# Will this change to a Trainium2 kernel pass its check?

The kernel runs 3 model parts in a row (qwen306, citri, f5) on the 8 cores of one Trainium2 chip. It is written with Tile and Bass and kept as a source tree under src/, which a build step joins into one file. The check builds it, runs it in the instruction-level simulator with the race detector on, and compares the outputs with a reference. The source before the change passes.

## The change

~~~diff
--- a/src/common/exchange.py
+++ b/src/common/exchange.py
@@ -43,6 +43,13 @@
             inc = way["dma_engine_mask"].bit_count()
         for got, (out, _) in zip(self.cc.sems[sem:], moves):
             self.cc.wait_inc(got, inc, acquire=[out])
+    def to_each(self, out, *moves, sem=0):
+        for arm, rank, route in self.arms():
+            for to, src in moves:
+                self.cc.remote_dma(out[:, rank], src, remote_sem=self.cc.sems[sem], **route(to))
+            peers = [logical_to_physical_core_id(arm.logical - rank + r, arm.node_id_4) for r in range(8)]
+            inc = sum(route(rank, frm=p)["dma_engine_mask"].bit_count() for p in peers)
+        self.cc.wait_inc(self.cc.sems[sem], inc, acquire=[out])
     def enter_zero(self, *outs):
         for _, rank, _ in self.arms():
             if not rank:
--- a/src/f5/attention.py
+++ b/src/f5/attention.py
@@ -86,7 +86,7 @@
 class Columns:
     def __init__(self, k, s):
         self.k, self.s, self.f = k, s, k.f
-        self.score, self.peak, self.turned, self.row, self.less, self.exp, self.mixed, self.scaled, self.back, self.out = ({} for _ in range(10))
+        self.score, self.peak, self.turned, self.row, self.less, self.exp, self.mixed, self.scaled = ({} for _ in range(8))
         self.even = lambda i: 2 + 2 * (i % 2)
     def scores(self, i):
         nc, f, s = self.k.nc, self.f, self.s
@@ -131,23 +131,16 @@
     def values(self, i, ready):
         nc, f, s = self.k.nc, self.f, self.s
         bank = self.k.arena.bank(6 + i % 2)[:, 0:130].rearrange("p (h n) -> p h n", h=2)
-        s.pe.need(self.exp[i], ready, self.out.get(i - 2))
+        s.pe.need(self.exp[i], ready, self.scaled.get(i - 2))
         for h in range(2):
             for kt in range(QT):
                 m = nc.tensor.matmul(bank[:, h, :], cols(f["probT"][:, i % 2, 512 * h : 512 * h + 512], kt), f["V"][:, kt, h, 0:65], start=kt == 0, stop=kt == QT - 1)
         self.mixed[i] = s.pe(m)
         rinv = f["rinv"][:, 2 * i : 2 * i + 2]
-        s.dve.need(self.mixed[i], self.back.get(i - 2))
+        s.dve.need(self.mixed[i])
         m = s.dve(nc.vector.reciprocal(out=rinv, in_=bank[:, :, 64]))
         s.dve.need(m)
-        self.scaled[i] = s.dve(nc.vector.tensor_tensor(out=f["mix"][:, i % 2, :].rearrange("p (h n) -> p h n", h=2), in0=bank[:, :, 0:64], in1=rinv.unsqueeze(2).to_broadcast([128, 2, 64]), op=ALU.mult))
-    def collect(self, i):
-        nc, f, s = self.k.nc, self.f, self.s
-        bank = self.k.arena.bank16(6 + i % 2)[:, 512:640]
-        s.pe.need(self.scaled[i])
-        self.back[i] = s.pe(turn_blocks(s, bank, [f["mix"][:, i % 2, :]]))
-        s.act.need(self.back[i])
-        self.out[i] = s.act(nc.scalar.copy(f["mS"][:, 2 * i : 2 * i + 2, :].rearrange("p s t -> p (s t)"), bank))
+        self.scaled[i] = s.dve(nc.vector.tensor_tensor(out=f[f"mix{i}"][:].rearrange("p (h n) -> p h n", h=2), in0=bank[:, :, 0:64], in1=rinv.unsqueeze(2).to_broadcast([128, 2, 64]), op=ALU.mult))
     def bring(self):
         nc, f, s, bank = self.k.nc, self.f, self.s, self.k.arena.bank16(5)
         s.act.need(s.pe(turn_blocks(s, bank, [cols(f["qb"][:, 2, :], i) for i in range(QT)])))
@@ -169,24 +162,20 @@
             if i + 2 < QT:
                 self.scores(i + 2)
             self.exponent(i)
-            if i > 1:
-                self.collect(i - 2)
             if i:
                 self.values(i - 1, ready)
         last = QT - 1
         self.values(last, ready)
-        self.collect(last - 1)
-        self.collect(last)
         s.ends_at(self.less[last], f["qkT"], f["row"], k.consts.ones)
         s.ends_at(self.turned[last], f["peak"])
         s.ends_at(self.mixed[last], f["V"], f["probT"])
-        s.ends_at(self.scaled[last], f["rinv"])
-        s.ends_at(self.back[last], f["mix"], k.consts.ident)
+        s.ends_at(self.scaled[last], f["rinv"], k.arena.psum[3])
+        s.ends_at(self.turned[last], k.consts.ident)
+        for i in range(QT):
+            s.ends_at(self.scaled[i], f[f"mix{i}"])
         s.ends_at(self.peak[last, 1], k.arena.psum[0])
         s.ends_at(self.exp[last - 1], k.arena.psum[1])
         s.ends_at(self.exp[last], k.arena.psum[2])
-        s.ends_at(self.out[last], k.arena.psum[3], f["mS"])
-        return self.out[last]
 def attention(k):
     with Section(k, "f5_attention") as s:
         Columns(k, s).run()
--- a/src/f5/mlp.py
+++ b/src/f5/mlp.py
@@ -24,12 +24,19 @@
     nc.scalar.preload_act_table(ACT.Gelu_apprx_tanh)
     s.dve(nc.vector.tensor_copy(f["h2"][:, :, 64:65], f["mod"][:, 8 * SHIFT_M : 8 * SHIFT_M + 8].unsqueeze(2)))
     warm(k, s, WARM["mix"], 5)
+    mix = []
+    for who, copy, half, bank in ((s.act, nc.scalar.copy, HALVES[0], 4), (s.dve, nc.vector.tensor_copy, HALVES[1], 7)):
+        wide = ar.bank16(bank)[:, 0:256]
+        turned = s.pe(turn_blocks(s, wide, [f["mR"][:, r, :] for r in range(half.start, half.stop)]))
+        who.need(turned)
+        mix += [who(copy(f["mA"][:, half, :], wide.rearrange("p (r t) -> p r t", t=64)))] * 4
+    s.ends_at(turned, f["mR"])
     s.pe.need(*[x for _, x in wo])
     x16 = []
     for g in range(4):
         bank, pair = ar.bank(g), range(2 * g, 2 * g + 2)
         for i in pair:
-            m = chain(s, cols(bank, i % 2, 64), [(cols(blocks(wo[r // 4][0].t, 4)[:, r % 4, :], i), f["mA"][:, r, :]) for r in range(KT)])
+            m = chain(s, cols(bank, i % 2, 64), [(cols(blocks(wo[r // 4][0].t, 4)[:, r % 4, :], i), f["mA"][:, r, :]) for r in range(KT)], mix)
             if i == 0:
                 s.sp.need(s.pe(m))
                 k.stream.pump(s, "fdown3")
--- a/src/f5/plan.py
+++ b/src/f5/plan.py
@@ -1,5 +1,5 @@
 from src.common.arena import BF16, F32, P
-from src.f5.config import SENDS, WIDE
+from src.f5.config import OWN, QT, SENDS, WIDE
 KEPT = {
     "turn": (5504, [P, P], BF16),
     "cosT": (6144, [P, 512], BF16),
@@ -35,12 +35,12 @@
     "V": (65536, [P, 4, 2, 66], BF16),
     "dg": (70912, [P, 64], F32),
     "row": (20480, [P, 2, 128], BF16),
-    "mix": (20992, [P, 2, 128], BF16),
+    **{f"mix{i}": (19456 + 256 * i, [P, 128], BF16) for i in range(QT)},
     "peak": (21504, [P, 8], BF16),
     "rinv": (21536, [P, 8], F32),
     "probT": (8192, [P, 2, 1024], BF16),
-    "mS": (12288, [P, 8, 64], BF16),
-    "mA": (13312, [P, 8, 64], BF16),
+    "mR": (12288, [OWN, 8, 128], BF16),
+    "mA": (14336, [P, 8, OWN], BF16),
     "x2": (17408, [P, 8, 64], F32),
     "h2": (61440, [P, 8, 66], BF16),
     "bup": (60928, [P, 16], F32),
--- a/src/schedule.py
+++ b/src/schedule.py
@@ -78,12 +78,12 @@
         x.gather_each(entry[1], sem=2, wait=True)
 def f5(k):
     f, q, rows = k.f, k.q, citri_output.rows(k)
-    with exchange(k, f["mA"][:], q["partRL"][:], *others(rows), sems=3) as x:
+    with exchange(k, f["mR"][:], q["partRL"][:], *others(rows), sems=3) as x:
         x.to_partner((q["partRL"][:], q["partSL"][:]), sem=1)
         x.to_zero(rows, sem=2)
         f5_attention.qkv(k)
         f5_attention.attention(k)
-        x.all_to_all([(f["mA"][:], f["mS"][:])], "R p S t -> S p R t")
+        x.to_each(f["mR"][:], *((to, f[f"mix{to // 2}"][64 * (to % 2) : 64 * (to % 2) + 64, :]) for to in range(8)))
     late.finish(k)
     moves = [qwen_output.rows(k, "B"), *([(f[f"y2all{i}"][:], f[f"y2all{i}"][:, 0])] for i in range(SENDS))]
     outs = others(*moves)
~~~

## Review

The diff adds to_each in src/common/exchange.py, where each core sends eight blocks to its peers through remote_dma and waits on a single semaphore. In the whole class around that hunk, how do arms, route and the existing all_to_all count increments?

~~~text
$ cat -n src/common/exchange.py | sed -n '1,75p'
1	from contextlib import contextmanager
2	from concourse import mybir
3	from concourse.replica_groups import CoreAddress, get_dma_mask_from_physical, logical_to_physical_core_id
4	ALL = [list(range(8))]
5	class Slots:
6	    def __init__(self, slot, others):
7	        self.slot, self.others = slot, others
8	    @staticmethod
9	    def of(out):
10	        return out if isinstance(out, Slots) else Slots(lambda r: out[:, r], [out[:, 1:]])
11	def others(*moves):
12	    return [ap for move in moves for out, _ in move for ap in Slots.of(out).others]
13	@contextmanager
14	def exchange(k, *outs, stream=None, sems=1):
15	    with k.tc.collective(replica_groups=ALL, shared_outs=list(outs), sems=sems, stream=stream, alternate_barrier_sems=True) as cc:
16	        yield Group(k, cc)
17	class Group:
18	    def __init__(self, k, cc):
19	        self.k, self.cc = k, cc
20	    def all_to_all(self, pairs, pattern, sem=0):
21	        inc = sum(self.cc.remote_dma_broadcast_einops(out, src, remote_sem=self.cc.sems[sem], rearrange=pattern) for out, src in pairs)
22	        self.cc.wait_inc(self.cc.sems[sem], inc, acquire=[out for out, _ in pairs])
23	    def all_gather(self, *moves, sem=0):
24	        inc = sum(self.cc.remote_dma_broadcast_einops(out, src, remote_sem=self.cc.sems[sem], repeat=pattern) for out, src, pattern in moves)
25	        self.cc.wait_inc(self.cc.sems[sem], inc, acquire=[out for out, _, _ in moves])
26	    def gather_each(self, *moves, sem=0, wait=False):
27	        for got, (out, src, pattern) in zip(self.cc.sems[sem:], moves):
28	            inc = self.cc.remote_dma_broadcast_einops(out, src, remote_sem=got, repeat=pattern)
29	            self.cc.wait_inc(got, inc, acquire=[out], block_collective=wait and out is moves[-1][0])
30	    def arms(self):
31	        for arm in self.k.tc.SwitchCoreId([mybir.EngineType.Pool]):
32	            rank, me = arm.logical % 8, arm.pa.phys
33	            def route(to, frm=me, arm=arm, rank=rank):
34	                phys = logical_to_physical_core_id(arm.logical - rank + to, arm.node_id_4)
35	                at = CoreAddress.from_physical(phys)
36	                return dict(pid=at.pnc, routing_id=at.rid, dma_engine_mask=get_dma_mask_from_physical(frm, phys))
37	            yield arm, rank, route
38	    def to_partner(self, *moves, sem=0):
39	        for _, rank, route in self.arms():
40	            way = route(rank ^ 1)
41	            for got, (out, src) in zip(self.cc.sems[sem:], moves):
42	                self.cc.remote_dma(out, src, remote_sem=got, **way)
43	            inc = way["dma_engine_mask"].bit_count()
44	        for got, (out, _) in zip(self.cc.sems[sem:], moves):
45	            self.cc.wait_inc(got, inc, acquire=[out])
46	    def enter_zero(self, *outs):
47	        for _, rank, _ in self.arms():
48	            if not rank:
49	                self.cc.wait_entry_barrier(synchronizes=list(outs))
50	    def to_zero(self, *moves, sem=0, after=None, entered=False):
51	        for arm, rank, route in self.arms():
52	            if not rank and not entered:
53	                self.cc.wait_entry_barrier(synchronizes=others(*moves))
54	            for got, move in zip(self.cc.sems[sem:], moves):
55	                if rank:
56	                    way = route(0)
57	                    sent = {} if after is None else dict(local_sem=self.cc.sems[after])
58	                    for out, src in move:
59	                        self.cc.remote_dma(Slots.of(out).slot(rank), src, remote_sem=got, **way, **sent)
60	                    if sent:
61	                        self.cc.wait_inc(sent["local_sem"], len(move) * way["dma_engine_mask"].bit_count(), acquire_for_writing=[src for _, src in move], block_collective=True)
62	                else:
63	                    peers = [logical_to_physical_core_id(arm.logical + r, arm.node_id_4) for r in range(1, 8)]
64	                    inc = sum(route(0, frm=p)["dma_engine_mask"].bit_count() for p in peers)
65	                    self.cc.wait_inc(got, inc * len(move), acquire=others(move))
~~~

The class shows the counts: to_partner takes the mask's bit count, to_zero sums route(0, frm=p), and to_each would sum over eight peers and wait outside the arms with the last arm's inc. The diff's plan hunk puts mix0 to mix3 in place of mix and mR in place of mS, and moves mA. Which tiles of src/f5/plan.py cover bytes 12288 to 16384 and 19456 to 20480, and with what shapes?

~~~text
$ cat -n src/f5/plan.py | sed -n '1,80p'
1	from src.common.arena import BF16, F32, P
2	from src.f5.config import SENDS, WIDE
3	KEPT = {
4	    "turn": (5504, [P, P], BF16),
5	    "cosT": (6144, [P, 512], BF16),
6	    "sinT": (7168, [P, 512], BF16),
7	}
8	TABLE = {
9	    "cnat": (74240, [P, 2, 4, 32], BF16),
10	    "c32": (66048, [32, 2, 512], BF16),
11	    "spread": (68096, [32, P], BF16),
12	    "th": (16128, [P, 8], F32),
13	    "sc16": (16160, [P, 8], BF16),
14	    "modS": (60992, [P, 6], F32),
15	    "mod": (16192, [P, 48], F32),
16	    "mod1": (61024, [P, 16], F32),
17	    "mb": (61088, [P, 16], F32),
18	    "bias": (61152, [P, 3], F32),
19	    "rs": (61184, [P, 1], F32),
20	    "sh16": (61216, [P, 8], BF16),
21	    "wt": (43008, [P, 384], F32),
22	    "xb": (0, [P, 8, 64], F32),
23	    "cen": (2048, [P, 8, 64], F32),
24	    "nrm": (4096, [P, 8, 64], F32),
25	    "sq": (8192, [P, 8, 64], BF16),
26	    "hS": (9216, [P, 6, 64], BF16),
27	    "rsS": (9984, [P, 64], F32),
28	    "rsA": (2048, [P, 8, 64], F32),
29	    "hA": (53824, [P, 8, 6, 64], BF16),
30	    "qn": (36864, [P, 3, 512], F32),
31	    "qb": (16384, [P, 3, 512], BF16),
32	    "t1": (45056, [P, 2, 512], BF16),
33	    "t2": (47104, [P, 2, 512], BF16),
34	    "qkT": (63488, [P, 2, 512], BF16),
35	    "V": (65536, [P, 4, 2, 66], BF16),
36	    "dg": (70912, [P, 64], F32),
37	    "row": (20480, [P, 2, 128], BF16),
38	    "mix": (20992, [P, 2, 128], BF16),
39	    "peak": (21504, [P, 8], BF16),
40	    "rinv": (21536, [P, 8], F32),
41	    "probT": (8192, [P, 2, 1024], BF16),
42	    "mS": (12288, [P, 8, 64], BF16),
43	    "mA": (13312, [P, 8, 64], BF16),
44	    "x2": (17408, [P, 8, 64], F32),
45	    "h2": (61440, [P, 8, 66], BF16),
46	    "bup": (60928, [P, 16], F32),
47	    "hid": (67840, [P, 16, 64], BF16),
48	    "y2T": (69888, [P, 8, 64], BF16),
49	    "x16": (71168, [P, 8, 64], BF16),
50	    **{f"y2all{i}": (36864 + 16 * WIDE * i, [64, 8, WIDE], BF16) for i in range(SENDS)},
51	}
52	PLACES = {
53	    "fqkv": 0, "fup0": 15360, "fup1": 23552, "fwo0": 31744, "fwo1": 57344, "fup2": 65536, "fup3": 73728,
54	    "fdown0": 81920, "fdown1": 90112, "fdown2": 98304, "fdown3": 106496,
55	}
56	def loads(ins):
57	    def cut(k, a=0, b=None):
58	        return lambda t: t[:].rearrange("p (k n) -> p k n", k=k)[:, :, a:b]
59	    def rows(w):
60	        return w.rearrange("(k p) n -> p k n", p=P)
61	    mod = [(f"fmod{j}", 3072, [(cut(4), rows(ins["f5_w_mod"][512 * j : 512 * (j + 1), :]))]) for j in range(2)]
62	    qkv = ("fqkv", 3072, [(cut(8, 128 * j, 128 * (j + 1)), rows(ins[f"f5_w_{n}"])) for j, n in enumerate("qkv")])
63	    wo = [(f"fwo{j}", 4096, [(cut(4), rows(ins["f5_w_o"][512 * j : 512 * (j + 1), :]))]) for j in range(2)]
64	    up = [(f"fup{j}", 4096, [(cut(8), rows(ins["f5_w_up"][:, 512 * j : 512 * (j + 1)]))]) for j in range(4)]
65	    down = [(f"fdown{j}", 4096, [(cut(4), rows(ins["f5_w_down"][512 * j : 512 * (j + 1), :]))]) for j in range(4)]
66	    return mod, [qkv, *up[:2], *wo, *up[2:], *down]
~~~

The plan shows qb ending at 19456 (16384 plus 3 times 512 times 2), row starting at 20480, and probT ending at 12288, so inside this table mix0 to mix3 fit in the gap. PLACES may use another base, and other tables may reach these bytes. How does src/common/arena.py place tiles, and what are bank, bank16 and psum?

~~~text
$ cat -n src/common/arena.py | sed -n '1,80p'
1	from concourse import mybir
2	BF16, F32 = mybir.dt.bfloat16, mybir.dt.float32
3	P = 128
4	RING = 126 * 1024
5	KEEP = RING
6	WORK = KEEP + 8192
7	TOTAL = 207 * 1024
8	class Arena:
9	    def __init__(self, nc, stack):
10	        self.nc = nc
11	        self.base = (nc.sbuf_base + 31) // 32 * 32
12	        stack.enter_context(nc.sbuf_tensor("arena", [P, TOTAL], mybir.dt.uint8))
13	        self.placed = {}
14	        self.warm = self.at("warm", [P, 512], BF16, KEEP + 4480)
15	        self.psum = [nc.alloc_psum_tensor(f"pair{i}", [P, 1024], F32) for i in range(4)]
16	    def at(self, name, shape, dtype, offset):
17	        size = 4 if dtype == F32 else 2
18	        for n in shape[1:]:
19	            size *= n
20	        assert offset + size <= TOTAL, (name, offset, size)
21	        t = self.nc.alloc_sbuf_tensor_at(name, list(shape), dtype, offset=self.base + offset)
22	        self.placed[name] = t
23	        return t
24	    def plan(self, table, prefix, base=WORK):
25	        return {n: self.at(f"{prefix}_{n}", shape, dtype, base + off) for n, (off, shape, dtype) in table.items()}
26	    def bank(self, i):
27	        return self.psum[i // 2][:, (i % 2) * 512 : (i % 2 + 1) * 512]
28	    def bank16(self, i):
29	        return self.bank(i).bitcast(BF16)
~~~

The arena maps bank i to half of psum[i // 2], so bank 4 lies in psum[2] and bank 7 in psum[3]; the ring and the work area have separate bases. The diff's mlp hunk turns blocks into banks 4 and 7. Who writes those banks around the hunk in src/f5/mlp.py, and which bank does warm touch?

~~~text
$ cat -n src/f5/mlp.py | sed -n '1,78p'
1	from concourse import mybir
2	from src.common.mm import blocks, chain, cols, turn_blocks
3	from src.common.norm import mean_over_width, rstd_diagonal, spread
4	from src.common.order import Section
5	from src.common.warm import warm
6	from src.f5.config import EPS, GATE_A, GATE_M, HT, KT, PARTS, SENDS, SHIFT_M, WARM, WIDE
7	ALU, ACT = mybir.AluOpType, mybir.ActivationFunctionType
8	HALVES = slice(0, 4), slice(4, 8)
9	DOWN, TURN = (2, 3, 4, 5), (0, 1, 6, 7)
10	def mlp(k):
11	    f, c = k.f, k.consts
12	    with Section(k, "f5_mlp") as s:
13	        x16 = project(k, s)
14	        h, sq, xb = centre(k, s, x16)
15	        gelu = up(k, s, h, sq)
16	        s.dve.need(xb)
17	        down(k, s, gelu)
18	        s.ends_at(x16[-1], f["x16"])
19	def gate(f, chunk, i):
20	    return f["mod"][:, 8 * chunk + i : 8 * chunk + i + 1]
21	def project(k, s):
22	    nc, f, ar = k.nc, k.f, k.arena
23	    wo = [k.stream.use(s, f"fwo{j}") for j in range(2)]
24	    nc.scalar.preload_act_table(ACT.Gelu_apprx_tanh)
25	    s.dve(nc.vector.tensor_copy(f["h2"][:, :, 64:65], f["mod"][:, 8 * SHIFT_M : 8 * SHIFT_M + 8].unsqueeze(2)))
26	    warm(k, s, WARM["mix"], 5)
27	    s.pe.need(*[x for _, x in wo])
28	    x16 = []
29	    for g in range(4):
30	        bank, pair = ar.bank(g), range(2 * g, 2 * g + 2)
31	        for i in pair:
32	            m = chain(s, cols(bank, i % 2, 64), [(cols(blocks(wo[r // 4][0].t, 4)[:, r % 4, :], i), f["mA"][:, r, :]) for r in range(KT)])
33	            if i == 0:
34	                s.sp.need(s.pe(m))
35	                k.stream.pump(s, "fdown3")
36	        last = s.pe(m)
37	        s.dve.need(last)
38	        for i in pair:
39	            x2 = s.dve(nc.vector.scalar_tensor_tensor(out=f["x2"][:, i, :], in0=cols(bank, i % 2, 64), scalar=gate(f, GATE_A, i), in1=f["xb"][:, i, :], op0=ALU.mult, op1=ALU.add))
40	        s.act.need(x2)
41	        x16.append(s.act(nc.scalar.copy(f["x16"][:, pair[0] : pair[1] + 1, :], f["x2"][:, pair[0] : pair[1] + 1, :])))
42	    for j in range(2):
43	        k.stream.free(s, f"fwo{j}", last)
44	    s.ends_at(last, f["mA"])
45	    return x16
46	def centre(k, s, x16):
47	    nc, f = k.nc, k.f
48	    acc = k.arena.bank(0)[:, 0:64]
49	    mean = mean_over_width(k, s, acc, [f["x16"][:, i, :] for i in range(KT)], x16)
50	    warm(k, s, WARM["square"], 5)
51	    s.dve.need(mean)
52	    wide = lambda ap: ap.unsqueeze(2).to_broadcast([128, 4, 64])
53	    h, sq = [], []
54	    for a in HALVES:
55	        m = s.dve(nc.vector.scalar_tensor_tensor(out=f["cen"][:, a, :], in0=acc.unsqueeze(1).to_broadcast([128, 4, 64]), scalar=-1.0, in1=f["x2"][:, a, :], op0=ALU.mult, op1=ALU.add))
56	        s.act.need(m)
57	        sq.append(s.act(nc.scalar.activation(f["sq"][:, a, :], f["cen"][:, a, :], ACT.Square)))
58	        s.dve.need(m)
59	        h.append(s.dve(nc.vector.tensor_tensor(out=f["h2"][:, a, 0:64], in0=f["cen"][:, a, :], in1=wide(f["mod1"][:, 8:16][:, a]), op=ALU.mult)))
60	    xb = s.dve(nc.vector.tensor_tensor(out=f["xb"][:], in0=f["x2"][:], in1=f["mb"][:, 8:16].unsqueeze(2).to_broadcast([128, KT, 64]), op=ALU.add))
61	    s.ends_at(h[1], f["mod1"])
62	    s.ends_at(sq[1], f["cen"])
63	    s.ends_at(xb, f["x2"], f["mb"])
64	    return h, sq, xb
65	def up(k, s, h, sq):
66	    nc, f, c, ar = k.nc, k.f, k.consts, k.arena
67	    items = [k.stream.use(s, f"fup{g}") for g in range(4)]
68	    def tiles(g, some, k0=0, k1=KT):
69	        s.pe.need(items[g][1])
70	        for i in some:
71	            pairs = [(cols(blocks(items[g][0].t, KT)[:, kk, :], i), f["h2"][:, kk, 0:65]) for kk in range(k0, k1)]
72	            m = chain(s, cols(ar.bank(4 + g), i, 65), pairs, [h[kk // 4] for kk in range(k0, k1)], first=not k0, more=k1 < KT)
73	        return m
74	    def bias(g):
75	        s.dve.need(done[g])
76	        added, four = ar.bank(4 + g)[:, 0:260].rearrange("p (k n) -> p k n", k=4)[:, :, 64], slice(4 * g, 4 * g + 4)
77	        return s.dve(nc.vector.tensor_tensor(out=f["bup"][:, four], in0=added, in1=c.span("f5_b_up")[:, four], op=ALU.add))
78	    for k0 in (0, 4):
~~~

project calls warm on bank 5 and issues wo chains on banks 0 to 3, so those lines show no writer of banks 4 and 7 before the new blocks; bank 4 is next written in up. Open hazards: PE reading mR before arrival, mix tiles released too early, waits lost. How do Section, need and ends_at in src/common/order.py tie raw instructions to tile waits?

~~~text
$ cat -n src/common/order.py | sed -n '1,80p'
1	from typing import NamedTuple
2	class Mark(NamedTuple):
3	    lane: object
4	    n: int
5	class Lane:
6	    def __init__(self, engine, sem):
7	        self.engine, self.sem, self.n, self.seen = engine, sem, 0, {}
8	    def __call__(self, inst):
9	        inst.then_inc(self.sem, 1)
10	        self.n += 1
11	        return Mark(self, self.n)
12	    def need(self, *marks):
13	        for m in marks:
14	            if m is not None and self.seen.get(m.lane, 0) < m.n:
15	                self.engine.wait_ge(m.lane.sem, m.n)
16	                self.seen[m.lane] = m.n
17	class Section:
18	    def __init__(self, kit, name):
19	        self.kit, self.name, nc = kit, name, kit.nc
20	        self.pe = Lane(nc.tensor, kit.sems["pe"])
21	        self.act = Lane(nc.scalar, kit.sems["act"])
22	        self.dve = Lane(nc.vector, kit.sems["dve"])
23	        self.pool = Lane(nc.gpsimd, kit.sems["pool"])
24	        self.sp = Lane(nc.sync, kit.sems["sp"])
25	        self.dmas, self.ends, self.done = {}, {}, {}
26	    def __enter__(self):
27	        self.guard = self.kit.tc.tile_critical(name=self.name, done=self.done)
28	        self.guard.__enter__()
29	        return self
30	    def dma(self, sem, out, in_, engine=None):
31	        lane = self.dmas.setdefault(id(sem), Lane(None, sem))
32	        (engine or self.kit.nc.sync).dma_start(out=out, in_=in_).then_inc(sem, 16)
33	        lane.n += 16
34	        return Mark(lane, lane.n)
35	    def ends_at(self, mark, *tensors):
36	        for t in tensors:
37	            self.ends[id(t)] = (t, mark)
38	    def __exit__(self, *exc):
39	        if exc[0] is None:
40	            for t, mark in self.ends.values():
41	                self.done.setdefault((mark.lane.sem, mark.n), []).append(t[:])
42	            for lane in (self.pe, self.act, self.dve, self.pool, self.sp, *self.dmas.values()):
43	                if lane.n:
44	                    self.done.setdefault((lane.sem, lane.n), [])
45	        return self.guard.__exit__(*exc)
~~~

Section keeps one end mark per tensor in a dictionary, so the last ends_at call wins, and done lists each tensor under its mark's semaphore and count. The diff moves the marks of ident to turned[last], and of psum[3] and mix0 to mix3 to scaled. In src/f5/attention.py, which banks and which identity readers stand around these marks?

~~~text
$ cat -n src/f5/attention.py | sed -n '86,165p'
86	class Columns:
87	    def __init__(self, k, s):
88	        self.k, self.s, self.f = k, s, k.f
89	        self.score, self.peak, self.turned, self.row, self.less, self.exp, self.mixed, self.scaled, self.back, self.out = ({} for _ in range(10))
90	        self.even = lambda i: 2 + 2 * (i % 2)
91	    def scores(self, i):
92	        nc, f, s = self.k.nc, self.f, self.s
93	        for h in range(2):
94	            rows, bank = slice(64 * h, 64 * h + 64), self.k.arena.bank(h)
95	            s.pe.need(self.peak.get((i - 1, h)))
96	            if i and not h:
97	                warm(self.k, s, WARM["tile"], 0)
98	            self.score[i, h] = s.pe(nc.tensor.matmul(bank, f["qkT"][rows, 0, 128 * i : 128 * i + 128], f["qkT"][rows, 1, :], start=True, stop=True))
99	        for h in range(2):
100	            s.dve.need(self.score[i, h])
101	            u = 2 * i + h
102	            self.peak[i, h] = s.dve(nc.vector.tensor_reduce(out=f["peak"][:, u : u + 1], in_=self.k.arena.bank(h), axis=mybir.AxisListType.X, op=ALU.max, negate=True))
103	    def turn(self, i, free=None):
104	        nc, f, s, bank = self.k.nc, self.f, self.s, self.k.arena.bank(self.even(i))[:, 0:128]
105	        if i < 2:
106	            zero = self.k.arena.warm[:, 0:128]
107	            s.pe.need(free)
108	            s.ends_at(s.pe(nc.tensor.matmul(bank, zero, zero, start=True, stop=True)), self.k.arena.warm)
109	        s.pe.need(self.peak[i, 0], self.peak[i, 1], self.exp.get(i - 2))
110	        for h in range(2):
111	            m = nc.tensor.matmul(bank[64 * h : 64 * h + 1, :], f["peak"][:, 2 * i + h : 2 * i + h + 1], self.k.consts.ident[:], start=True, stop=True)
112	        self.turned[i] = s.pe(m)
113	        s.act.need(self.turned[i], self.less.get(i - 2))
114	        self.row[i] = s.act(nc.scalar.activation(f["row"][0:65, i % 2, :], bank[0:65, :], ACT.Copy, scale=1024.0))
115	    def columns(self, i):
116	        nc, f, s = self.k.nc, self.f, self.s
117	        s.pe.need(self.row[i])
118	        rows, banks = [slice(64 * h, 64 * h + 64) for h in range(2)], [self.k.arena.bank(self.even(i) + h) for h in range(2)]
119	        for h in range(2):
120	            one = slice(64 * h, 64 * h + 1)
121	            nc.tensor.matmul(banks[h], self.k.consts.ones[one, :], f["row"][one, i % 2, :].unsqueeze(1).to_broadcast([1, QT, 128]), start=True, stop=False)
122	        for kt in range(QT):
123	            for h in range(2):
124	                m = nc.tensor.matmul(cols(banks[h], kt), f["qkT"][rows[h], 1, 128 * kt : 128 * kt + 128], f["qkT"][rows[h], 0, 128 * i : 128 * i + 128], start=False, stop=kt == QT - 1)
125	                if kt == QT - 1:
126	                    self.less[i] = s.pe(m)
127	    def exponent(self, i):
128	        s = self.s
129	        s.act.need(self.less[i], self.mixed.get(i - 2))
130	        self.exp[i] = s.act(self.k.nc.scalar.activation(self.f["probT"][:, i % 2, :], self.k.arena.psum[1 + i % 2][:, :], ACT.Exp))
131	    def values(self, i, ready):
132	        nc, f, s = self.k.nc, self.f, self.s
133	        bank = self.k.arena.bank(6 + i % 2)[:, 0:130].rearrange("p (h n) -> p h n", h=2)
134	        s.pe.need(self.exp[i], ready, self.out.get(i - 2))
135	        for h in range(2):
136	            for kt in range(QT):
137	                m = nc.tensor.matmul(bank[:, h, :], cols(f["probT"][:, i % 2, 512 * h : 512 * h + 512], kt), f["V"][:, kt, h, 0:65], start=kt == 0, stop=kt == QT - 1)
138	        self.mixed[i] = s.pe(m)
139	        rinv = f["rinv"][:, 2 * i : 2 * i + 2]
140	        s.dve.need(self.mixed[i], self.back.get(i - 2))
141	        m = s.dve(nc.vector.reciprocal(out=rinv, in_=bank[:, :, 64]))
142	        s.dve.need(m)
143	        self.scaled[i] = s.dve(nc.vector.tensor_tensor(out=f["mix"][:, i % 2, :].rearrange("p (h n) -> p h n", h=2), in0=bank[:, :, 0:64], in1=rinv.unsqueeze(2).to_broadcast([128, 2, 64]), op=ALU.mult))
144	    def collect(self, i):
145	        nc, f, s = self.k.nc, self.f, self.s
146	        bank = self.k.arena.bank16(6 + i % 2)[:, 512:640]
147	        s.pe.need(self.scaled[i])
148	        self.back[i] = s.pe(turn_blocks(s, bank, [f["mix"][:, i % 2, :]]))
149	        s.act.need(self.back[i])
150	        self.out[i] = s.act(nc.scalar.copy(f["mS"][:, 2 * i : 2 * i + 2, :].rearrange("p s t -> p (s t)"), bank))
151	    def bring(self):
152	        nc, f, s, bank = self.k.nc, self.f, self.s, self.k.arena.bank16(5)
153	        s.act.need(s.pe(turn_blocks(s, bank, [cols(f["qb"][:, 2, :], i) for i in range(QT)])))
154	        v = s.act(nc.scalar.copy(f["V"][:, :, :, 0:64], bank[:, 0:512].rearrange("p (i h n) -> p i h n", i=QT, h=2)))
155	        s.ends_at(v, f["qb"])
156	        return v
157	    def run(self):
158	        k, s, f = self.k, self.s, self.f
159	        self.scores(0)
160	        warm(k, s, WARM["fill"], 6)
161	        self.turn(0)
162	        self.scores(1)
163	        ready = self.bring()
164	        warm(k, s, WARM["fill"], 6)
165	        for i in range(QT):
~~~

The identity is read in turn and in bring, both before values(3), and psum[3]'s readers in values are DVE up to scaled[3], so those marks look sound. In mlp the new blocks are 64 partitions of 128 columns instead of 128 by 128. Does turn_blocks in src/common/mm.py cut the identity to 64 rows?

~~~text
$ grep -rnE 'turn_blocks|\bdef |is_transpose|ident\b|f\["(mix|mS|mA)"\]|transpose|OWN\b' src/common/mm.py
1:def chain(s, acc, pairs, ready=None, first=True, more=False):
7:def blocks(t, k):
9:def cols(ap, i, n=128):
11:def turn_blocks(s, bank, sources):
15:        m = s.kit.nc.tensor.transpose(bank[0:rows, at : at + width], x, s.kit.consts.ident[0:width, 0:width])
~~~

turn_blocks takes a square of the identity with side width and writes bank[0:rows, at:at+width], so 64-row blocks appear to fit 256 columns. The open points are to_each's count and sends: a send to the own core, a last arm's inc for all cores, and partitions 64 to 127 landing on 0 to 63. Where are remote_dma, the entry barrier and the mask defined?

~~~text
$ grep -rnE 'def (remote_dma|remote_dma_broadcast\w*|wait_inc|wait_entry_barrier|get_dma_mask_from_physical|collective|_ensure_\w*|tile_critical|SwitchCoreId|_?remote_dma\w*|logical_to_physical_core_id)\b' lib/concourse
(library or docs, not printed)
~~~

That search pointed to remote_dma at lib/concourse/tile.py line 1108, wait_entry_barrier at line 1200 and the mask at lib/concourse/libnrt.py line 702. to_each rests on remote_dma first. What does Tile do for one remote_dma that names no local_sem?

~~~text
$ cat -n lib/concourse/tile.py | sed -n '1108,1187p'
(library or docs, not printed)
~~~

Independently of remote_dma, the count in to_each sums bit counts of masks, one of them for a core to itself, and takes the last arm's value for all cores. The earlier search pointed to the mask function at lib/concourse/libnrt.py line 702. On what does the mask depend, and does it have a case for equal source and destination?

~~~text
$ cat -n lib/concourse/libnrt.py | sed -n '660,738p'
(library or docs, not printed)
~~~

For a send that names no local_sem, Tile picks the completion semaphore that frees the source; the mask lines depend on routing id and SE pair, with no case for equal cores, but the sizes were not shown. Memory stays open: which tiles of other tables lie near 12288 to 15360 or 19456 to 20480, and where is late.finish called?

~~~text
$ grep -rnE '\.plan\(|\.at\(|def finish|f5_mlp\.mlp|late\.|: \((8|9|1[0-5]|19|20)[0-9]{3}, \[' src
src/citri/mix.py:76:            k.late.project(s, "gate", 1, 7)
src/citri/mix.py:77:            k.late.silu(s, 0, 4)
src/citri/mix.py:78:            k.late.product(s, 0, 5)
src/citri/mix.py:79:            k.late.silu(s, 1, 7)
src/citri/mix.py:81:            k.late.project(s, "up", 1, 2)
src/citri/mix.py:122:            k.late.project(s, "gate", 2, 7)
src/citri/mix.py:186:                k.late.product(s, 1, 2)
src/citri/mix.py:187:                k.late.silu(s, 2, 7)
src/citri/plan.py:10:    "pre0": (8576, [P, 4, 92], F32),
src/citri/plan.py:11:    "cen": (10784, [P, 6, 92], F32),
src/citri/plan.py:13:    "pre1": (14112, [P, 4, 92], F32),
src/citri/plan.py:14:    "bias": (15616, [P, 12], F32),
src/citri/plan.py:15:    "mean": (15680, [P, 92], F32),
src/citri/plan.py:16:    "rstd": (10048, [P, 92], F32),
src/citri/plan.py:22:    "sums": (20800, [P, 12, 2], F32),
src/citri/plan.py:23:    "g1": (20896, [P, 6], F32),
src/citri/plan.py:24:    "g16": (20928, [P, 6], BF16),
src/citri/plan.py:29:    "part": (20992, [P, 6], F32),
src/schedule.py:28:    k.stream.plan([*qplan.loads(k.ins), *blocks[0], *mod], long=qplan.FIRST)
src/schedule.py:29:    k.stream.plan(blocks[1], cplan.PLACES)
src/schedule.py:30:    k.stream.plan(rest, fplan.PLACES)
src/schedule.py:31:    k.late = late.Late(k)
src/schedule.py:87:    late.finish(k)
src/schedule.py:93:        f5_mlp.mlp(k)
src/qwen306/mlp.py:101:def finish(k):
src/qwen306/mlp.py:122:        late.project(s, "gate", 0, 4)
src/qwen306/mlp.py:123:        late.project(s, "up", 0, 5)
src/qwen306/plan.py:7:    "ropeA": (20480, [P, 8, 2, 128], BF16),
src/qwen306/plan.py:28:    "probT": (8192, [P, 2, 2048], BF16),
src/qwen306/plan.py:39:    "hidO": (20480, [P, 12, EARLY], BF16),
src/qwen306/plan.py:41:    "h2P": (8576, [P, 8, EARLY], BF16),
src/qwen306/plan.py:42:    "h2S": (14720, [P, 8, EARLY], BF16),
src/qwen306/late.py:76:def finish(k):
src/common/arena.py:14:        self.warm = self.at("warm", [P, 512], BF16, KEEP + 4480)
src/common/arena.py:25:        return {n: self.at(f"{prefix}_{n}", shape, dtype, base + off) for n, (off, shape, dtype) in table.items()}
src/common/stream.py:21:            item.t = self.kit.arena.at(f"w_{name}", [P, cols], BF16, item.at)
src/f5/plan.py:25:    "sq": (8192, [P, 8, 64], BF16),
src/f5/plan.py:26:    "hS": (9216, [P, 6, 64], BF16),
src/f5/plan.py:27:    "rsS": (9984, [P, 64], F32),
src/f5/plan.py:37:    "row": (20480, [P, 2, 128], BF16),
(49 lines in all)
~~~

late.finish is called at src/schedule.py line 87 and f5_mlp at line 93, and src/qwen306/plan.py has tiles near the moved bytes, such as h2S at 14720. Which qwen tiles does the late half use, and where do they lie?

~~~text
$ cat -n src/qwen306/plan.py | sed -n '1,78p'
1	from src.common.arena import BF16, F32, P
2	from src.qwen306.config import EARLY, GROUPS, LATE
3	QKV = (("q", 0, 256), ("k", 256, 128), ("v", 384, 128))
4	TABLE = {
5	    **{f"xin{i}": (2048 * i, [P, 1024], BF16) for i in range(8)},
6	    "xT": (66048, [P, 4, 8, 128], BF16),
7	    "ropeA": (20480, [P, 8, 2, 128], BF16),
8	    "ropeB": (24576, [P, 8, 2, 128], BF16),
9	    "cos": (32768, [P, 8, 64], BF16),
10	    "sin": (33792, [P, 8, 64], BF16),
11	    "gain": (35840, [P, 256], BF16),
12	    "ga16": (36352, [P, 8], BF16),
13	    "ga": (36384, [P, 8], F32),
14	    "qk": (36864, [P, 2, 384], BF16),
15	    "t1": (38400, [P, 2, 384], BF16),
16	    "t2": (39936, [P, 2, 384], BF16),
17	    "rop": (41472, [P, 2, 384], BF16),
18	    "junkx0": (43008, [P, 1024], BF16),
19	    "junkx1": (16384, [P, 1024], BF16),
20	    "junk": (28672, [P, 2, 384], BF16),
21	    "stat": (45056, [P, 128], F32),
22	    "qkT": (45568, [P, 3, 1024], BF16),
23	    "V": (30208, [P, 8, 130], BF16),
24	    "mix": (34816, [P, 2, 256], BF16),
25	    "peak": (36416, [P, 16], F32),
26	    "rinv": (36480, [P, 16], F32),
27	    **{f"prob{i}": (4096 * i, [P, 2, 1024], BF16) for i in range(2)},
28	    "probT": (8192, [P, 2, 2048], BF16),
29	    "wsq": (53760, [P, 2048], BF16),
30	    "wsk": (64000, [P, 1024], BF16),
31	    "wsv": (18432, [P, 1024], BF16),
32	    **{f"mix{side}{half}": (at, [P, 8, 2, 64], BF16)
33	       for side, half, at in (("S", "A", 53760), ("S", "B", 55808), ("R", "A", 57856), ("R", "B", 59904))},
34	    "xo": (61952, [P, 1024], BF16),
35	    "xoT": (64000, [P, 8, 128], BF16),
36	    "x2T": (0, [P, 8, 128], F32),
37	    "sqT": (16384, [P, 8, 128], BF16),
38	    "h2T": (18432, [P, 8, 128], BF16),
39	    "hidO": (20480, [P, 12, EARLY], BF16),
40	    "hidP": (4096, [P, 12, EARLY], BF16),
41	    "h2P": (8576, [P, 8, EARLY], BF16),
42	    "h2S": (14720, [P, 8, EARLY], BF16),
43	    **{f"part{side}{i}": (at + 960 * i, [P, (6, 2)[i], EARLY], BF16) for side, at in (("S", 10624), ("R", 70144)) for i in range(2)},
44	    "sil": (36864, [P, 2, 4 * EARLY], F32),
45	    "h2L": (22880, [P, 2, 8, LATE], BF16),
46	    "hidL": (24416, [P, 12, 2 * LATE], BF16),
47	    "silL0": (26720, [P, 8 * LATE], F32),
48	    "silL1": (28256, [P, 8 * LATE], F32),
49	    "xL": (6656, [P, 8, LATE], F32),
50	    "partSL": (49152, [P, 8, LATE], BF16),
51	    "partRL": (50688, [P, 8, LATE], BF16),
52	    "rb": (30720, [P, 128], F32),
53	    "y0T": (31232, [P, 8, 128], BF16),
54	    "rowsA": (33280, [P, 1024], BF16),
55	}
56	IN_RING = {"y0B": (40960, [P, 8, 1024], BF16)}
57	FIRST = [f"w{w}" for w, _, _ in QKV] + [f"wo{j}" for j in range(4)]
58	def loads(ins):
59	    def cut(k):
60	        return lambda t: t[:].rearrange("p (k n) -> p k n", k=k)
61	    def rows(w):
62	        return w.rearrange("(k p) n -> p k n", p=P)
63	    out = [(f"w{w}", 8 * n, [(cut(8), ins[f"qwen306_w_{w}"].rearrange("(p k) n -> p k n", k=8))]) for w, _, n in QKV]
64	    for j in range(4):
65	        out.append((f"wo{j}", 4096, [(cut(4), rows(ins["qwen306_w_o"][512 * j : 512 * (j + 1), :]))]))
66	    for j in range(GROUPS):
67	        for w in ("gate", "up"):
68	            out.append((f"{w}{j}", 4096, [(cut(8), rows(ins[f"qwen306_w_{w}"][:, 512 * j : 512 * (j + 1)]))]))
69	    for j in range(GROUPS):
70	        out.append((f"down{j}", 4096, [(cut(4), rows(ins["qwen306_w_down"][512 * j : 512 * (j + 1), :]))]))
71	    return out
~~~

The qwen table puts the late tiles h2L, hidL, silL0, silL1, xL, partSL, partRL, rb and y0T at starts outside 12288 to 15360 and 19456 to 20480. Still open are the mask sizes per core pair, the partition rules of the send, tile_critical and the rest of citri's table. The remaining question is whether any of these open points makes the changed kernel fail.

## Verdict

1. The change sends untransposed halves of mix0 to mix3 into mR and transposes after arrival in project.
2. In attention the old guards were back and out. Now values waits for scaled[i-2], the reader of its bank (attention.py 133-143); separate mix tiles remove the overwrite. The last reader of psum[3] is scaled[3]; bring and turn read ident, ending at turned[3].
3. Memory: qb ends at 16384 + 3*512*2 = 19456 and row starts at 20480, leaving room for the mix tiles. mR spans 12288 to 14336, mA 14336 to 15360; probT ends at 12288. Listed late tiles start elsewhere. Citri tiles outside the grep's range are open.
4. In mlp, bank 4 is in psum[2] and bank 7 in psum[3] (arena.py 26-29); warm uses bank 5, the projection banks 0 to 3. PE receives both copies' marks through chain before mA, and up reuses banks 4 and 7 later.
5. turn_blocks cuts the identity by width, so 64-row blocks likely fit 256 columns. Block order matches the old rank order.
6. The greatest risk is to_each: the last arm's sum serves every core. Masks depend on routing id and SE, and a core to itself likely counts as its sibling. Equal sums and the move from partitions 64-127 to 0-63 stay open, but likely hold. For sends without local_sem, as here, Tile picks the completion semaphore that frees the source (tile.py 1119-1123).
7. No hazard was shown to fire.

Forecast: passes.

## The check

~~~text
tile_stack_qwen306_citri_f5.py: 34 modules, 2151 lines
Relative error of output 0 in the simulator: 3.196e-03
Relative error of output 1 in the simulator: 3.697e-03
Relative error of output 2 in the simulator: 4.525e-03
1 passed
~~~

## What the pass rests on

The run passed, so no open point made it fail. The mark scaled[i-2] in values replaced out[i-2] as the guard of banks 6 and 7, but a peak wait on the same vector lane might already cover it. In which order does run call scores, turn, exponent and values, and is the peak of a later column issued after scaled[i-2]?

~~~text
$ cat -n src/f5/attention.py | sed -n '128,182p'
128	        s = self.s
129	        s.act.need(self.less[i], self.mixed.get(i - 2))
130	        self.exp[i] = s.act(self.k.nc.scalar.activation(self.f["probT"][:, i % 2, :], self.k.arena.psum[1 + i % 2][:, :], ACT.Exp))
131	    def values(self, i, ready):
132	        nc, f, s = self.k.nc, self.f, self.s
133	        bank = self.k.arena.bank(6 + i % 2)[:, 0:130].rearrange("p (h n) -> p h n", h=2)
134	        s.pe.need(self.exp[i], ready, self.scaled.get(i - 2))
135	        for h in range(2):
136	            for kt in range(QT):
137	                m = nc.tensor.matmul(bank[:, h, :], cols(f["probT"][:, i % 2, 512 * h : 512 * h + 512], kt), f["V"][:, kt, h, 0:65], start=kt == 0, stop=kt == QT - 1)
138	        self.mixed[i] = s.pe(m)
139	        rinv = f["rinv"][:, 2 * i : 2 * i + 2]
140	        s.dve.need(self.mixed[i])
141	        m = s.dve(nc.vector.reciprocal(out=rinv, in_=bank[:, :, 64]))
142	        s.dve.need(m)
143	        self.scaled[i] = s.dve(nc.vector.tensor_tensor(out=f[f"mix{i}"][:].rearrange("p (h n) -> p h n", h=2), in0=bank[:, :, 0:64], in1=rinv.unsqueeze(2).to_broadcast([128, 2, 64]), op=ALU.mult))
144	    def bring(self):
145	        nc, f, s, bank = self.k.nc, self.f, self.s, self.k.arena.bank16(5)
146	        s.act.need(s.pe(turn_blocks(s, bank, [cols(f["qb"][:, 2, :], i) for i in range(QT)])))
147	        v = s.act(nc.scalar.copy(f["V"][:, :, :, 0:64], bank[:, 0:512].rearrange("p (i h n) -> p i h n", i=QT, h=2)))
148	        s.ends_at(v, f["qb"])
149	        return v
150	    def run(self):
151	        k, s, f = self.k, self.s, self.f
152	        self.scores(0)
153	        warm(k, s, WARM["fill"], 6)
154	        self.turn(0)
155	        self.scores(1)
156	        ready = self.bring()
157	        warm(k, s, WARM["fill"], 6)
158	        for i in range(QT):
159	            self.columns(i)
160	            if i + 1 < QT:
161	                self.turn(i + 1, ready)
162	            if i + 2 < QT:
163	                self.scores(i + 2)
164	            self.exponent(i)
165	            if i:
166	                self.values(i - 1, ready)
167	        last = QT - 1
168	        self.values(last, ready)
169	        s.ends_at(self.less[last], f["qkT"], f["row"], k.consts.ones)
170	        s.ends_at(self.turned[last], f["peak"])
171	        s.ends_at(self.mixed[last], f["V"], f["probT"])
172	        s.ends_at(self.scaled[last], f["rinv"], k.arena.psum[3])
173	        s.ends_at(self.turned[last], k.consts.ident)
174	        for i in range(QT):
175	            s.ends_at(self.scaled[i], f[f"mix{i}"])
176	        s.ends_at(self.peak[last, 1], k.arena.psum[0])
177	        s.ends_at(self.exp[last - 1], k.arena.psum[1])
178	        s.ends_at(self.exp[last], k.arena.psum[2])
179	def attention(k):
180	    with Section(k, "f5_attention") as s:
181	        Columns(k, s).run()
~~~

In the printed run order, scores(3) is issued in iteration 1 before values(0), so every peak mark precedes scaled[0] and scaled[1] on the vector lane and covers neither. Without scaled.get(i - 2), values(2) and values(3) reuse banks 6 and 7 unguarded. Does the check notice the missing wait, and under which name?

In src/f5/attention.py line 134 the wait on self.scaled.get(i - 2) holds the PE matmuls of values(2) and values(3) back until the vector engine has finished reading banks 6 and 7 for values(0) and values(1), in lines 141 and 143. The marks exp[i] and ready come from the scalar engine, and the peak marks precede scaled[0] on the vector lane, so the lines read show no other order. Without the wait, the PE overwrite should be a data race with those vector reads of psum[3].

~~~diff
--- a/src/f5/attention.py
+++ b/src/f5/attention.py
@@ -131,7 +131,7 @@
     def values(self, i, ready):
         nc, f, s = self.k.nc, self.f, self.s
         bank = self.k.arena.bank(6 + i % 2)[:, 0:130].rearrange("p (h n) -> p h n", h=2)
-        s.pe.need(self.exp[i], ready, self.scaled.get(i - 2))
+        s.pe.need(self.exp[i], ready)
         for h in range(2):
             for kt in range(QT):
                 m = nc.tensor.matmul(bank[:, h, :], cols(f["probT"][:, i % 2, 512 * h : 512 * h + 512], kt), f["V"][:, kt, h, 0:65], start=kt == 0, stop=kt == QT - 1)
~~~

A data race: the race detector likely raises RaceCondition on psum[3], bank 6, between a PE matmul of values(2) at line 137 and a vector read of values(0) at line 141 or 143.

~~~text
tile_stack_qwen306_citri_f5.py: 34 modules, 2151 lines
E   concourse.bass_interp.WorkerRaceCondition: Worker process crashed during simulation: 1 (exit code 1), 2 (exit code 1), 3 (exit code 1), 4 (exit code 1), 5 (exit code 1), 6 (exit code 1), 7 (exit code 1), 8 (exit code 1)
E   Worker 1 raised bass_rust.PsumBankConflict: PSUM bank conflict (core 0): PE WRITE(pair3) and the earlier DVE READ(pair3) both use PSUM bank 6, partitions 0-31, and nothing orders them: the earlier instruction is DVE instruction #395 and engine PE is only synchronized with DVE instructions through #393. Two engines may not access one 2048-byte PSUM bank within the same 32-partition quadrant at the same time, reads included and whether or not their bytes overlap (here partitions 0-127 on DVE and 0-127 on PE): the bank is one single-ported RAM per partition and the hardware does not arbitrate. On trn2 the NEFF runs to completion and NRT reports TRAINIUM_NC_ERROR_TYPE_PSUM_COLLISION (NRT_EXEC_COMPLETED_WITH_ERR, code 1004), a colliding read can return corrupted data and a colliding Activation or DVE write is mostly dropped; measured for every pairing of a PE write, an Activation read or write and a DVE read or write in one block, clean across quadrants and across banks. Order the two with a semaphore wait, or put them on different banks. (neuron-cc's scheduler fences such pairs, in a
E   Prior Instruction I-8422 : DVE TensorTensor wait:S[lane_dve]>=351 out=[dt.bfloat16@timed_kernel/f_mix0_241_set:[[128, 128], [1, 128]]] in=[dt.float32@pair3_set:[[1024, 128], [65, 2], [1, 64]], dt.float32@timed_kernel/f_rinv_246_set:[[8, 128], [1, 2], [0, 64]]] op=AluOpType.mult  update:S[lane_dve]++1 layer=timed_kernel
E   Current Instruction I-8468 :  PE Matmult wait:S[lane_act]>=175 out=[dt.float32@pair3_set:[[1024, 128], [1, 65]]] in=[dt.bfloat16@timed_kernel/f_V_238_set:[[528, 128], [1, 65]], dt.bfloat16@timed_kernel/f_probT_247_set:[[2048, 128], [1, 128]]] start_tensor_calc=True stop_tensor_calc=False tile_size=(128, 128) tile_position=(0, 0)  layer=timed_kernel
E   Prior READ AP: PhysicalAccessPattern(ap=[[1024, 128], [65, 2], [1, 64]], offset=0, dtype=dt.float32, dynamic_ap_info=None, memref='pair3', memsetref='pair3_set', shape_register=None, bass_ap=None)
E   Current WRITE AP: PhysicalAccessPattern(ap=[[1024, 128], [1, 65]], offset=0, dtype=dt.float32, dynamic_ap_info=None, memref='pair3', memsetref='pair3_set', shape_register=None, bass_ap=None)
E   Prior Instruction Traceback:
E     File "test_sim_stack_qwen306_citri_f5.py", line 1161, in test_tile_stack_qwen306_citri_f5
E       _rtest()
E     File "test_sim_stack_qwen306_citri_f5.py", line 867, in test_tile_stack_qwen306_citri_f5
E       _ret = tile_stack_qwen306_citri_f5_kernel(tc, ins, outs)
E     File "src/main.py:12, in tile_stack_qwen306_citri_f5_kernel
E       schedule__run(common_kit__Kit(tc, ins, outs, stack))
E     File "src/schedule.py:36, in schedule__run
E       schedule__f5(k)
E     File "src/schedule.py:85, in schedule__f5
E       f5_attention__attention(k)
E     File "src/f5/attention.py:181, in f5_attention__attention
E       f5_attention__Columns(k, s).run()
E     File "src/f5/attention.py:166, in run
E       self.values(i - 1, ready)
E     File "src/f5/attention.py:143, in values
E       self.scaled[i] = s.dve(nc.vector.tensor_tensor(out=f[f"mix{i}"][:].rearrange("p (h n) -> p h n", h=2), in0=bank[:, :, 0:64], in1=rinv.unsqueeze(2).to_broadcast([128, 2, 64]), op=f5_attention__ALU.mult))
E   Current Instruction Traceback:
E     File "test_sim_stack_qwen306_citri_f5.py", line 1161, in test_tile_stack_qwen306_citri_f5
E       _rtest()
E     File "test_sim_stack_qwen306_citri_f5.py", line 867, in test_tile_stack_qwen306_citri_f5
E       _ret = tile_stack_qwen306_citri_f5_kernel(tc, ins, outs)
E     File "src/main.py:12, in tile_stack_qwen306_citri_f5_kernel
E       schedule__run(common_kit__Kit(tc, ins, outs, stack))
E     File "src/schedule.py:36, in schedule__run
E       schedule__f5(k)
E     File "src/schedule.py:85, in schedule__f5
E       f5_attention__attention(k)
E     File "src/f5/attention.py:181, in f5_attention__attention
E       f5_attention__Columns(k, s).run()
E     File "src/f5/attention.py:166, in run
E       self.values(i - 1, ready)
E     File "src/f5/attention.py:137, in values
E       m = nc.tensor.matmul(bank[:, h, :], common_mm__cols(f["probT"][:, i % 2, 512 * h : 512 * h + 512], kt), f["V"][:, kt, h, 0:65], start=kt == 0, stop=kt == f5_config__QT - 1)
E   (The other workers' errors are in this exception's `raised`, and on stderr.)
1 failed
~~~

## Why

In src/f5/attention.py, values(i) writes PSUM bank 6 + i % 2, which the vector engine reads for values(i - 2). The changed kernel, which passed, makes PE wait for scaled[i - 2], the mark of line 143's read. With only that wait removed, worker 1 reported a PE write to pair3, bank 6, unordered with the earlier vector read that produced mix0. The runs do not isolate to_each's count, the placement of mR and mA, or the turns in src/f5/mlp.py.

The verdict was right, and the forecast for the removed wait foresaw the place but missed the printed name: it expected RaceCondition, whereas worker 1 raised PsumBankConflict, under WorkerRaceCondition.

Across the three versions, reuse of bank 6 by values(2) held where PE waited for scaled[0] or the later out[0], and failed where that wait was removed.

Read before the verdict: src/common/exchange.py:1-75, src/f5/plan.py:1-80, src/common/arena.py:1-80, src/f5/mlp.py:1-78, src/common/order.py:1-80, src/f5/attention.py:86-165, lib/concourse/tile.py:1108-1187, lib/concourse/libnrt.py:660-738, src/qwen306/plan.py:1-78.
